# Will this change to a Trainium2 kernel pass its check?

The kernel runs 3 model parts in a row (stable3, qwenmoe, mobilellm) on the 8 cores of one Trainium2 chip. It is written with Tile and Bass and kept as a source tree under src/, which a build step joins into one file. The check builds it, runs it in the instruction-level simulator with the race detector on, and compares the outputs with a reference. The source before the change passes.

## The change

~~~diff
--- a/src/mobilellm/cache.py
+++ b/src/mobilellm/cache.py
@@ -1,27 +1,27 @@
 from src.common.section import Section
 from src.common.transpose import to_columns
-from src.mobilellm.config import E, J, S4, S8, UNITS
-PER_BANK = 9
-BATCHES = UNITS * J // 2 // PER_BANK
+from src.mobilellm.config import E, J, S, UNITS
+SPLIT = 5
 def run(k):
     with Section(k, "m_cache", banks=(6, 7)) as s:
-        read = {}
-        for b in range(BATCHES):
-            read[b % 2] = turn(k, s, b, read.get(b % 2, ()))
-def turn(k, s, b, free):
-    raw, kT = k.stream["m_kraw"], k.buf("m_kT")
-    pair, u = b % 2, b // 2 * PER_BANK
-    ps, done = k.bank(f"m_cache_ps{b}"), []
+        read, turns = [(), ()], 0
+        for block in range(J):
+            for first, last in ((0, SPLIT), (SPLIT, UNITS // 2)):
+                read[turns % 2] = turn(k, s, turns, block, first, last, read[turns % 2])
+                turns += 1
+def turn(k, s, bank, block, first, last, free):
+    raw, kT, n = k.stream["m_kraw"], k.buf("m_kT"), last - first
+    ps, done = k.bank(f"m_cache_ps{bank}"), []
     s.wait("pe", *free)
-    for i in range(PER_BANK):
-        out = ps[:, i, :, :].rearrange("p w s -> p (w s)")
-        mm = to_columns(k, out, raw[:, u + i, pair * 2 * E : (pair + 1) * 2 * E], S8)
+    for i in range(n):
+        at = ((first + i) * J + block) * 2 * E
+        mm = to_columns(k, ps[:, i, :, :].rearrange("p w s -> p (w s)"), raw[:].rearrange("p u f -> p (u f)")[:, at : at + 2 * E], 128)
     turned = s.mark("pe", mm)
     for z, lane in enumerate(("dve", "act")):
+        unit, j = divmod(2 * block + z, J)
         s.wait(lane, turned)
-        at = (pair * 2 + z) * S4
         for w in range(2):
-            copy = k.evac(kT[w * E : (w + 1) * E, u : u + PER_BANK, at : at + S4], ps[z * E : (z + 1) * E, :, w, :], lane)
+            copy = k.evac(kT[w * E : (w + 1) * E, 2 * first + unit : 2 * last : 2, j * S : (j + 1) * S], ps[z * E : (z + 1) * E, 0:n, w, :], lane)
         done.append(s.mark(lane, copy))
     return done
 
--- a/src/mobilellm/config.py
+++ b/src/mobilellm/config.py
@@ -4,7 +4,6 @@
 HALVES = ((0, 5), (5, K))
 STEP = 3
 SEQS = 12
-HALF = SEQS // 2
 KV = 3
 GROUP = 3
 HEADS = KV * GROUP
@@ -16,11 +15,10 @@
 CACHES = SEQS * KV
 UNITS = CACHES // 2
 ROW = 64
-ROWS = ROW + HALF * HEADS
-S4, J = 48, 4
-S8 = 2 * S4
+ROWS = ROW + UNITS * GROUP
+S, J = 64, 3
 SPAN = PAST + 1
-CHUNKS = 6
+CHUNKS = 5
 HEAD_PAIRS = [("q", 0), ("q", 128), ("q", 256), ("q", 384), ("q", 448), ("k", 0), ("k", 64)]
 TURNS = [(0, 0, 4, 0, 2), (1, 0, 4, 1, 2), (1, 4, 1, 8, 1), (0, 5, 1, 9, 1), (1, 5, 2, 10, 1)]
 
--- a/src/mobilellm/mix.py
+++ b/src/mobilellm/mix.py
@@ -1,50 +1,52 @@
 from src.common.transpose import to_columns
 from src.common.views import steps
-from src.mobilellm.config import E, GROUP, HALF, HEADS, J, KV, ROW, ROWS, SEQS, UNITS
+from src.mobilellm.config import E, GROUP, HEADS, J, KV, ROW, ROWS, SEQS, UNITS
 def transpose(k, s, p_done, pn_done):
     p, pn, pT, pnT = k.buf("m_p"), k.buf("m_pn"), k.buf("m_pT"), k.buf("m_pnT")
     s.wait("pe", p_done)
     done = []
-    for h, lane in enumerate(("dve", "act")):
-        ps = k.bank(f"m_pT_ps{h}")
-        for j in range(J // 2):
-            mm = to_columns(k, ps[:, j, :], p[0:ROWS, h * J // 2 + j, :, :].rearrange("m w s -> m (w s)"), ROWS)
+    for h, (lane, js) in enumerate((("dve", slice(0, 2)), ("act", slice(2, J)))):
+        ps, n = k.bank(f"m_pT_ps{h}"), js.stop - js.start
+        for j in range(n):
+            mm = to_columns(k, ps[:, j, :], p[0:ROWS, js.start + j, :, :].rearrange("m w s -> m (w s)"), ROWS)
         s.wait(lane, s.mark("pe", mm))
-        done.append(s.mark(lane, k.evac(pT[:, h * J // 2 : (h + 1) * J // 2, :], ps[:], lane)))
+        done.append(s.mark(lane, k.evac(pT[:, js, :], ps[:, 0:n, :], lane)))
     ps = k.bank("m_pnT_ps")
     s.wait("pe", pn_done)
     s.wait("act", s.mark("pe", to_columns(k, ps[:], pn[0:ROWS, :], ROWS)))
     return done, s.mark("act", k.evac(pnT[:], ps[:], "act"))
 def run(k, s, pT_done, new_done):
-    nc, raw, v, pT, pnT, mix, mixT = k.nc, k.stream["m_vraw"], k.buf("m_v"), k.buf("m_pT"), k.buf("m_pnT"), k.buf("m_mix"), k.buf("m_mixT")
-    ps = k.bank("m_mix_ps")
+    nc, v, pT, pnT, mix, mixT = k.nc, k.buf("m_v"), k.buf("m_pT"), k.buf("m_pnT"), k.buf("m_mix"), k.buf("m_mixT")
+    raw, ps, first = k.stream["m_vraw"], k.bank("m_mix_ps"), True
     s.wait("pe", *pT_done)
-    for u in range(UNITS):
-        b, h = u // KV, u % KV
-        out = steps(ps[:, 0, b, h * GROUP : h * GROUP + 1], (SEQS * HEADS, 2), (HALF * HEADS, 2), (1, GROUP))
-        for pair in range(J // 2):
-            rhs = steps(pT[:, 2 * pair, u * GROUP : u * GROUP + 1], (ROWS, 2), (ROW, 2), (1, GROUP))
-            lhsT = raw[:, u, pair * 2 * E : (pair + 1) * 2 * E]
-            nc.tensor.matmul(out, lhsT, rhs, start=u + pair == 0, stop=False, skip_group_check=True)
+    for i in range(UNITS * J // 2):
+        lhsT = raw[:].rearrange("p u f -> p (u f)")[:, i * 2 * E : (i + 1) * 2 * E]
+        for z in range(2):
+            u, j = divmod(2 * i + z, J)
+            rhs = steps(pT[:, j, u * GROUP : u * GROUP + 1], (ROW, 2), (1, GROUP))
+            nc.tensor.matmul(ps[:, z, u * 2 * GROUP : (u + 1) * 2 * GROUP], lhsT, rhs, start=first, stop=False, skip_group_check=True)
+            first = False
     s.wait("pe", *new_done)
     for h in range(KV):
-        at = slice(h * GROUP, h * GROUP + 1)
-        new = steps(pnT[:, at], (ROW, 2), (HEADS, HALF), (1, GROUP))
-        out = steps(ps[:, 0, 0, at], (HALF * HEADS, 2), (HEADS, HALF), (1, GROUP))
-        mm = nc.tensor.matmul(out, v[:, h, :, :].rearrange("b w e -> b (w e)"), new, start=False, stop=True, skip_group_check=True)
+        for odd in range(2):
+            cache = KV * odd + h
+            row = cache % 2 * ROW + cache // 2 * GROUP
+            new = steps(pnT[:, row : row + 1], (KV * GROUP, SEQS // 2), (1, GROUP))
+            out = steps(ps[:, 0, cache * GROUP : cache * GROUP + 1], (2 * HEADS, SEQS // 2), (1, GROUP))
+            mm = nc.tensor.matmul(out, v[:, h, :, :].rearrange("b w e -> b (w e)"), new, start=False, stop=True, skip_group_check=True)
     mixed = s.mark("pe", mm)
     s.free(raw, mixed)
     for z, lane in enumerate(("dve", "act")):
         s.wait(lane, mixed)
         on = slice(z * 64, (z + 1) * 64)
-        s.wait("pe", s.mark(lane, k.evac(mix[on, :], ps[on, z, :, :].rearrange("p b h -> p (b h)"), lane)))
+        s.wait("pe", s.mark(lane, k.evac(mix[on, :], ps[on, z, :], lane)))
     return fold(k, s, mix, mixT)
 def fold(k, s, mix, mixT):
     ps, table = k.bank("m_fold_ps"), k.const.fold.rearrange("p (z m) -> p z m", z=2)
-    for h in range(KV):
-        to, z = slice(h // 2 * GROUP, (h // 2 + 1) * GROUP), h % 2
-        columns = steps(mix[:, h * GROUP : h * GROUP + 1], (1, GROUP), (HEADS, SEQS))
-        mm = k.nc.tensor.matmul(ps[:, to, :], table[:, z, :], columns, start=h != 1, stop=h != 0)
+    for z in range(2):
+        n = len(range(z, HEADS, 2))
+        columns = steps(mix[:, z : z + 1], (2, n), (HEADS, SEQS))
+        mm = k.nc.tensor.matmul(ps[:, 0:n, :], table[:, z, :], columns, start=z == 0, stop=z == 1, skip_group_check=True)
     s.wait("dve", s.mark("pe", mm))
     return s.mark("dve", k.evac(mixT[:], ps[:], "dve"))
 
--- a/src/mobilellm/out_proj.py
+++ b/src/mobilellm/out_proj.py
@@ -1,10 +1,10 @@
 from src.common.rows import columns
-from src.mobilellm.config import CHUNKS, GROUP, K, STEP
+from src.mobilellm.config import CHUNKS, K, STEP
 def run(k, s, mixT_done):
     wo, mixT, z, half = k.stream["m_wo"], k.buf("m_mixT"), k.buf("m_z"), k.buf("m_half")
     ps = k.bank("m_out_ps")
     s.wait("pe", mixT_done)
-    for n, group in ((128, range(GROUP)), (64, range(GROUP, CHUNKS))):
+    for n, group in ((128, range(CHUNKS - 1)), (64, (CHUNKS - 1,))):
         for j in range(K):
             for c in group:
                 last = c == CHUNKS - 1
--- a/src/mobilellm/plan.py
+++ b/src/mobilellm/plan.py
@@ -1,6 +1,6 @@
 from src.common.stream import Load
 from src.common.types import BF16, F32
-from src.mobilellm.config import BATCH, CHUNKS, E, FC, GROUP, HALVES, HEAD_PAIRS, HEADS, HIDDEN, J, K, KV, ROWS, S4, S8, SEQS, SPAN, STEP, UNITS, WIDTH
+from src.mobilellm.config import BATCH, CACHES, CHUNKS, E, FC, GROUP, HALVES, HEAD_PAIRS, HEADS, HIDDEN, J, K, KV, ROWS, S, SEQS, SPAN, STEP, UNITS, WIDTH
 def buffers(a):
     a.add("m_angle16", (1, 2, 128), BF16, "start", "s_hand")
     a.add("m_angle", (128, 2), F32, "s_hand", "s_hand")
@@ -17,9 +17,9 @@
     a.add("m_v", (SEQS, KV, 2, E), BF16, "m_attn", "m_attn")
     a.add("m_stat", (128, 2), F32, "m_attn", "m_attn")
     a.add("m_e", (128, SPAN), F32, "m_attn", "m_attn")
-    a.add("m_p", (128, J, 2, S4), BF16, "start", "m_attn")
+    a.add("m_p", (128, J, 2, S), BF16, "start", "m_attn")
     a.add("m_pn", (128, SEQS), BF16, "start", "m_attn")
-    a.add("m_pT", (S8, J, ROWS), BF16, "m_attn", "m_attn")
+    a.add("m_pT", (128, J, ROWS), BF16, "m_attn", "m_attn")
     a.add("m_pnT", (SEQS, ROWS), BF16, "m_attn", "m_attn")
     a.add("m_mix", (128, SEQS * HEADS), BF16, "m_attn", "m_attn")
     a.add("m_mixT", (128, CHUNKS, SEQS), BF16, "m_attn", "m_out")
@@ -38,16 +38,16 @@
     banks(a)
 def banks(a):
     a.bank("m_angle_ps", (128, 2), F32, 5)
-    a.bank("m_cache_ps", (128, UNITS // 2, 2, S4), BF16, 6, 7, 6, 7)
+    a.bank("m_cache_ps", (128, 5, 2, S), BF16, 6, 7, 6, 7, 6, 7)
     a.bank("m_ss_ps", (128, SEQS), F32, 5)
     a.bank("m_qk_ps", (128, len(HEAD_PAIRS), SEQS), F32, 6)
-    a.bank("m_turn_ps", (128, HEADS + KV, SEQS), F32, 5)
+    a.bank("m_turn_ps", (128, (GROUP + 1) * CACHES), F32, 5)
     a.bank("m_rv_ps", (SEQS, 1), F32, 2)
     a.bank("m_v_ps", (SEQS, KV * E), F32, 6)
     a.bank("m_scores_ps", (128, SPAN), F32, 4)
-    a.bank("m_pT_ps", (S8, J // 2, ROWS), BF16, 5, 7)
+    a.bank("m_pT_ps", (128, 2, ROWS), BF16, 5, 7)
     a.bank("m_pnT_ps", (SEQS, ROWS), BF16, 3)
-    a.bank("m_mix_ps", (128, 2, SEQS, HEADS), F32, 4)
+    a.bank("m_mix_ps", (128, 2, SEQS * HEADS), F32, 4)
     a.bank("m_fold_ps", (128, CHUNKS, SEQS), F32, 7)
     a.bank("m_out_ps", (128, K, SEQS), F32, 5)
     for i, (lo, hi) in enumerate(HALVES):
@@ -59,13 +59,8 @@
     a.bank("m_y_ps", (128, STEP, BATCH), F32, 4, 5, 6)
     a.bank("m_rows_ps", (BATCH, 128, STEP), F32, 7, 2, 3)
 def cache(k, name):
-    src = k.ins[f"mobilellm_{name}_past"][:, :, :, :].rearrange("b h (s j) e -> s (b h) (j e)", j=J)
-    pieces = []
-    for u in range(0, UNITS, UNITS // 2):
-        for w in range(2):
-            view = lambda t, w=w, u=u: t[w * S4 : (w + 1) * S4, u : u + UNITS // 2, :]
-            pieces.append((view, src[:, w * UNITS + u : w * UNITS + u + UNITS // 2, :]))
-    return [Load(f"m_{name}raw", (S8, UNITS, J * E), BF16, pieces)]
+    src = k.ins[f"mobilellm_{name}_past"][:, :, :, :].rearrange("b h (s j) e -> (b h s) (j e)", j=J).rearrange("(u p) f -> p u f", p=128)
+    return [Load(f"m_{name}raw", (128, UNITS, J * E), BF16, [(lambda t: t[:], src)])]
 def rows(k, name):
     return k.ins[f"mobilellm_{name}"][:, :].rearrange("(s p r) f -> p s r f", p=128, r=STEP)
 def by_step(t):
@@ -75,9 +70,10 @@
 def v(k):
     return [Load("m_wv", (128, K, KV * E), BF16, [(by_step, rows(k, "w_v"))])]
 def out(k):
-    w = k.ins["mobilellm_w_o"][:, :].rearrange("(h g e) d -> h e g d", h=KV, g=GROUP)
-    views = (lambda t: t[0:E, 0:GROUP, :], lambda t: t[E : 2 * E, 0:GROUP, :], lambda t: t[0:E, GROUP:, :])
-    return [Load("m_wo", (128, CHUNKS, WIDTH), BF16, [(view, w[h]) for h, view in enumerate(views)])]
+    w, n = k.ins["mobilellm_w_o"], CHUNKS - 1
+    pairs = (lambda t: t[:, 0:n, :], w[0 : n * 128, :].rearrange("(c p) d -> p c d", p=128))
+    single = (lambda t: t[0:E, n, :], w[n * 128 :, :])
+    return [Load("m_wo", (128, CHUNKS, WIDTH), BF16, [pairs, single])]
 SHAPES = {"gate": (128, K, HIDDEN), "up": (128, K, HIDDEN), "down": (128, FC, WIDTH)}
 def mlp(k):
     return [Load(f"m_w{n}", SHAPES[n], BF16, [(by_step, rows(k, f"w_{n}"))]) for n in SHAPES]
--- a/src/mobilellm/qkv.py
+++ b/src/mobilellm/qkv.py
@@ -3,7 +3,7 @@
 from src.common.norms import inverse_root
 from src.common.types import ACT, ALU
 from src.common.views import steps
-from src.mobilellm.config import E, GROUP, HALF, HEAD_PAIRS, HEADS, K, KV, PAST, ROW, SEQS, TURNS, WIDTH
+from src.mobilellm.config import CACHES, E, GROUP, HEAD_PAIRS, HEADS, K, KV, PAST, ROW, SEQS, TURNS, UNITS, WIDTH
 def norm(k, s, ps_x):
     nc, g = k.nc, columns(k, "mobilellm_g_a")
     k.touch(ps_x)
@@ -32,19 +32,19 @@
     return s.mark("dve", nc.vector.tensor_mul(k.buf("m_qk")[:], ps[:], k.buf("m_r")[:].unsqueeze(1).to_broadcast([128, n, SEQS])))
 def rotate(k, s, qk_done):
     qk, turn, qb, kT = k.buf("m_qk"), k.buf("m_turn"), k.buf("m_qb"), k.buf("m_kT")
-    ps = k.bank("m_turn_ps")
+    ps, keys = k.bank("m_turn_ps"), GROUP * CACHES
     s.wait("pe", qk_done)
     for z, first, pairs, head, step in TURNS:
-        out = steps(ps[:, head, :], (step * SEQS, pairs), (1, SEQS))
+        at, seq = (head, HEADS) if head < HEADS else (keys + head - HEADS, KV)
+        out = steps(ps[:, at : at + 1], (step, pairs), (seq, SEQS))
         mm = k.nc.tensor.matmul(out, turn[:, z, :], qk[:, first : first + pairs, :].rearrange("p c b -> p (c b)"), start=True, stop=True)
     turned, done = s.mark("pe", mm), []
     for w, lane in enumerate(("dve", "act")):
-        on, seqs = slice(w * 64, (w + 1) * 64), slice(w * HALF, (w + 1) * HALF)
+        on = slice(w * 64, (w + 1) * 64)
         s.wait(lane, turned)
-        blocks = steps(qb[on, 0, 0:1], (KV * (128 + GROUP), HALF), (128 + GROUP, KV), (1, GROUP), at=w * ROW)
-        k.evac(blocks, ps[on, 0:HEADS, seqs].rearrange("p (h g) b -> p b h g", g=GROUP), lane)
-        new = kT[on, :, PAST].rearrange("p (b h) -> p b h", h=KV)
-        done.append(s.mark(lane, k.evac(new, ps[on, HEADS:, seqs].rearrange("p h b -> p b h"), lane)))
+        blocks = steps(qb[on, 0, 0:1], (128 + GROUP, UNITS), (1, GROUP), at=w * ROW)
+        k.evac(blocks, steps(ps[on, w * GROUP : w * GROUP + 1], (2 * GROUP, UNITS), (1, GROUP)), lane)
+        done.append(s.mark(lane, k.evac(kT[on, :, PAST], steps(ps[on, keys + w : keys + w + 1], (2, UNITS)), lane)))
     return done
 def values(k, s):
     nc, xg, wv, rv = k.nc, k.buf("m_xg"), k.stream["m_wv"], k.buf("m_rv")
--- a/src/mobilellm/scores.py
+++ b/src/mobilellm/scores.py
@@ -1,6 +1,6 @@
 from src.common.softmax import softmax
 from src.common.types import ALU
-from src.mobilellm.config import HALF, HEADS, J, PAST, ROW, ROWS, SCALE, SPAN, UNITS
+from src.mobilellm.config import GROUP, J, PAST, ROW, ROWS, SCALE, SPAN, UNITS
 def run(k, s, blocks_done, meanwhile):
     nc, qb, kT = k.nc, k.buf("m_qb"), k.buf("m_kT")
     ps = k.bank("m_scores_ps")
@@ -15,7 +15,7 @@
     pn_done = s.mark("pool", nc.gpsimd.tensor_scalar(pn[0:ROWS, :], k.const.new[0:ROWS, :], e[:, PAST:SPAN], stat[:, 0:1], ALU.mult, ALU.mult))
     s.wait("dve", r_done)
     for w in range(2):
-        on = slice(w * ROW, w * ROW + HALF * HEADS)
+        on = slice(w * ROW, w * ROW + UNITS * GROUP)
         past = e[on, 0:PAST].rearrange("m (j s) -> m j s", j=J)
         p_done = s.mark("dve", nc.vector.tensor_scalar(p[on, :, w, :], past, stat[on, 0:1], None, ALU.mult))
     return p_done, pn_done
--- a/src/mobilellm/tables.py
+++ b/src/mobilellm/tables.py
@@ -1,5 +1,5 @@
 import numpy as np
-from src.mobilellm.config import HALF, HEADS, ROW, SEQS
+from src.mobilellm.config import CACHES, GROUP, KV, ROW, SEQS
 def tables():
     turn = np.zeros((128, 2, 2, 128))
     fold = np.zeros((128, 2, 128))
@@ -10,8 +10,8 @@
                 turn[z * 64 + e, z, 1, w * 64 + (e + 32) % 64] = 1 if e < 32 else -1
                 fold[w * 64 + e, z, z * 64 + e] = 1
     new = np.zeros((128, SEQS))
-    for b in range(SEQS):
-        m = ROW * (b // HALF) + b % HALF * HEADS
-        new[m : m + HEADS, b] = 1
+    for cache in range(CACHES):
+        m = cache % 2 * ROW + cache // 2 * GROUP
+        new[m : m + GROUP, cache // KV] = 1
     return {"turn": turn.reshape(128, 512), "new": new, "fold": fold.reshape(128, 256)}
 
~~~

## Review

The change re-lays the MobileLLM key and value caches from 48-position halves to 64-position rows. Which constants does config.py hold before the change, so that shapes can be worked out?

~~~text
$ cat -n src/mobilellm/config.py | sed -n '1,60p'
1	BATCH = 48
2	WIDTH = 1152
3	K = WIDTH // 128
4	HALVES = ((0, 5), (5, K))
5	STEP = 3
6	SEQS = 12
7	HALF = SEQS // 2
8	KV = 3
9	GROUP = 3
10	HEADS = KV * GROUP
11	E = 64
12	PAST = 192
13	HIDDEN = 384
14	FC = HIDDEN // 128
15	SCALE = 0.125
16	CACHES = SEQS * KV
17	UNITS = CACHES // 2
18	ROW = 64
19	ROWS = ROW + HALF * HEADS
20	S4, J = 48, 4
21	S8 = 2 * S4
22	SPAN = PAST + 1
23	CHUNKS = 6
24	HEAD_PAIRS = [("q", 0), ("q", 128), ("q", 256), ("q", 384), ("q", 448), ("k", 0), ("k", 64)]
25	TURNS = [(0, 0, 4, 0, 2), (1, 0, 4, 1, 2), (1, 4, 1, 8, 1), (0, 5, 1, 9, 1), (1, 5, 2, 10, 1)]
~~~

The diff shows parts of plan.py only. Which full list of buffers, lifetimes and PSUM banks does plan.py give, and which tiles share banks 4 to 7?

~~~text
$ cat -n src/mobilellm/plan.py | sed -n '1,80p'
1	from src.common.stream import Load
2	from src.common.types import BF16, F32
3	from src.mobilellm.config import BATCH, CHUNKS, E, FC, GROUP, HALVES, HEAD_PAIRS, HEADS, HIDDEN, J, K, KV, ROWS, S4, S8, SEQS, SPAN, STEP, UNITS, WIDTH
4	def buffers(a):
5	    a.add("m_angle16", (1, 2, 128), BF16, "start", "s_hand")
6	    a.add("m_angle", (128, 2), F32, "s_hand", "s_hand")
7	    a.add("m_turn", (128, 2, 128), BF16, "s_hand", "m_attn")
8	    a.add("m_turn32", (128, 2, 128), F32, "s_hand", "s_hand")
9	    a.add("m_qb", (128, UNITS, 128), BF16, "start", "m_attn")
10	    a.add("m_kT", (128, UNITS, SPAN + 1), BF16, "s_hand", "m_attn")
11	    a.add("m_xg", (128, K, SEQS), BF16, "m_attn", "m_attn")
12	    a.add("m_sq", (128, K, SEQS), BF16, "m_attn", "m_attn")
13	    a.add("m_half", (128, K, SEQS), F32, "m_attn", "m_out")
14	    a.add("m_r", (128, SEQS), F32, "m_attn", "m_attn")
15	    a.add("m_rv", (SEQS, 1), F32, "m_attn", "m_attn")
16	    a.add("m_qk", (128, len(HEAD_PAIRS), SEQS), BF16, "m_attn", "m_attn")
17	    a.add("m_v", (SEQS, KV, 2, E), BF16, "m_attn", "m_attn")
18	    a.add("m_stat", (128, 2), F32, "m_attn", "m_attn")
19	    a.add("m_e", (128, SPAN), F32, "m_attn", "m_attn")
20	    a.add("m_p", (128, J, 2, S4), BF16, "start", "m_attn")
21	    a.add("m_pn", (128, SEQS), BF16, "start", "m_attn")
22	    a.add("m_pT", (S8, J, ROWS), BF16, "m_attn", "m_attn")
23	    a.add("m_pnT", (SEQS, ROWS), BF16, "m_attn", "m_attn")
24	    a.add("m_mix", (128, SEQS * HEADS), BF16, "m_attn", "m_attn")
25	    a.add("m_mixT", (128, CHUNKS, SEQS), BF16, "m_attn", "m_out")
26	    a.add("m_z", (128, K, SEQS), BF16, "m_attn", "m_out")
27	    a.add("m_zs", (128, 8, K, SEQS), BF16, "start", "m_mlp")
28	    a.add("m_h", (128, K, BATCH), BF16, "m_mlp", "m_mlp")
29	    a.add("m_sq3", (128, K, BATCH), BF16, "m_mlp", "m_mlp")
30	    a.add("m_x3", (128, K, BATCH), F32, "m_mlp", "m_finish")
31	    a.add("m_r3", (128, 3, BATCH), F32, "m_mlp", "m_mlp")
32	    a.add("m_t", (128, 3, FC, BATCH), F32, "m_mlp", "m_mlp")
33	    a.add("m_hidT", (128, FC, BATCH), BF16, "m_mlp", "m_mlp")
34	    a.add("m_part", (128, K, BATCH), BF16, "m_mlp", "m_finish")
35	    a.add("m_parts", (128, 8, K, BATCH), BF16, "q_hand", "m_finish")
36	    a.add("m_yT", (128, K, BATCH), BF16, "m_finish", "m_finish")
37	    a.add("m_y", (BATCH, WIDTH), BF16, "m_finish", "m_finish")
38	    banks(a)
39	def banks(a):
40	    a.bank("m_angle_ps", (128, 2), F32, 5)
41	    a.bank("m_cache_ps", (128, UNITS // 2, 2, S4), BF16, 6, 7, 6, 7)
42	    a.bank("m_ss_ps", (128, SEQS), F32, 5)
43	    a.bank("m_qk_ps", (128, len(HEAD_PAIRS), SEQS), F32, 6)
44	    a.bank("m_turn_ps", (128, HEADS + KV, SEQS), F32, 5)
45	    a.bank("m_rv_ps", (SEQS, 1), F32, 2)
46	    a.bank("m_v_ps", (SEQS, KV * E), F32, 6)
47	    a.bank("m_scores_ps", (128, SPAN), F32, 4)
48	    a.bank("m_pT_ps", (S8, J // 2, ROWS), BF16, 5, 7)
49	    a.bank("m_pnT_ps", (SEQS, ROWS), BF16, 3)
50	    a.bank("m_mix_ps", (128, 2, SEQS, HEADS), F32, 4)
51	    a.bank("m_fold_ps", (128, CHUNKS, SEQS), F32, 7)
52	    a.bank("m_out_ps", (128, K, SEQS), F32, 5)
53	    for i, (lo, hi) in enumerate(HALVES):
54	        a.bank(f"m_x3_ps{i}", (128, hi - lo, BATCH), F32, 5 + i)
55	        a.bank(f"m_down_ps{i}", (128, hi - lo, BATCH), F32, 3 + i)
56	    a.bank("m_ss3_ps", (128, BATCH), F32, 2)
57	    a.bank("m_gate_ps", (128, FC, BATCH), F32, 7)
58	    a.bank("m_up_ps", (128, FC, BATCH), F32, 4)
59	    a.bank("m_y_ps", (128, STEP, BATCH), F32, 4, 5, 6)
60	    a.bank("m_rows_ps", (BATCH, 128, STEP), F32, 7, 2, 3)
61	def cache(k, name):
62	    src = k.ins[f"mobilellm_{name}_past"][:, :, :, :].rearrange("b h (s j) e -> s (b h) (j e)", j=J)
63	    pieces = []
64	    for u in range(0, UNITS, UNITS // 2):
65	        for w in range(2):
66	            view = lambda t, w=w, u=u: t[w * S4 : (w + 1) * S4, u : u + UNITS // 2, :]
67	            pieces.append((view, src[:, w * UNITS + u : w * UNITS + u + UNITS // 2, :]))
68	    return [Load(f"m_{name}raw", (S8, UNITS, J * E), BF16, pieces)]
69	def rows(k, name):
70	    return k.ins[f"mobilellm_{name}"][:, :].rearrange("(s p r) f -> p s r f", p=128, r=STEP)
71	def by_step(t):
72	    return t[:].rearrange("p (s r) f -> p s r f", r=STEP)
73	def qk(k):
74	    return [Load(f"m_w{n}", (128, K, heads * E), BF16, [(by_step, rows(k, f"w_{n}"))]) for n, heads in (("q", HEADS), ("k", KV))]
75	def v(k):
76	    return [Load("m_wv", (128, K, KV * E), BF16, [(by_step, rows(k, "w_v"))])]
77	def out(k):
78	    w = k.ins["mobilellm_w_o"][:, :].rearrange("(h g e) d -> h e g d", h=KV, g=GROUP)
79	    views = (lambda t: t[0:E, 0:GROUP, :], lambda t: t[E : 2 * E, 0:GROUP, :], lambda t: t[0:E, GROUP:, :])
80	    return [Load("m_wo", (128, CHUNKS, WIDTH), BF16, [(view, w[h]) for h, view in enumerate(views)])]
~~~

The diff names helper files outside the mobilellm folder. Which files make up the whole of src/, so that the placement, bank and section code can be found?

~~~text
$ wc -l src/*
    1 src/NAME
  206 src/build.py
   37 src/common/arena.py
   43 src/common/consts.py
   15 src/common/exchange.py
   27 src/common/gains.py
   30 src/common/kernel.py
   28 src/common/norms.py
   33 src/common/pipeline.py
    3 src/common/rows.py
   39 src/common/section.py
    8 src/common/softmax.py
   30 src/common/stream.py
   19 src/common/to_first.py
    2 src/common/transpose.py
   32 src/common/turn.py
   11 src/common/types.py
    3 src/common/views.py
   27 src/main.py
   18 src/mobilellm/attention.py
   26 src/mobilellm/cache.py
   25 src/mobilellm/config.py
   20 src/mobilellm/enter.py
   29 src/mobilellm/finish.py
   49 src/mobilellm/mix.py
   69 src/mobilellm/mlp.py
   15 src/mobilellm/out_proj.py
   83 src/mobilellm/plan.py
   59 src/mobilellm/qkv.py
   21 src/mobilellm/scores.py
   16 src/mobilellm/tables.py
   16 src/qwenmoe/config.py
   29 src/qwenmoe/down.py
    9 src/qwenmoe/enter.py
   37 src/qwenmoe/gate_up.py
   34 src/qwenmoe/hand_over.py
   20 src/qwenmoe/norm.py
   49 src/qwenmoe/plan.py
  110 src/schedule.py
   12 src/stable3/config.py
   20 src/stable3/down.py
   26 src/stable3/gate_up.py
   22 src/stable3/hand_over.py
   23 src/stable3/norm.py
   35 src/stable3/plan.py
 1466 total
~~~

Config has PAST 192, UNITS 18, J 4; plan puts m_cache_ps in banks 6 and 7; src/ has an arena.py. How does arena.py place buffers and banks?

~~~text
$ cat -n src/common/arena.py | sed -n '1,37p'
1	from src.common.types import SIZE
2	BANK = 2048
3	BANKS = 8
4	STEP = 32
5	def per_partition(shape, dtype):
6	    n = SIZE[dtype]
7	    for d in shape[1:]:
8	        n *= d
9	    return n
10	class Arena:
11	    def __init__(self, stages, base, limit):
12	        self.order = {name: i for i, name in enumerate(stages)}
13	        self.base, self.limit = base, limit
14	        self.want, self.at, self.psum = {}, {}, {}
15	    def add(self, name, shape, dtype, first, last):
16	        assert name not in self.want, name
17	        span = (self.order[first], self.order[last])
18	        assert span[0] <= span[1], name
19	        size = -(-per_partition(shape, dtype) // STEP) * STEP
20	        self.want[name] = (shape, dtype, span, size)
21	    def bank(self, name, shape, dtype, *numbers):
22	        assert per_partition(shape, dtype) <= BANK and all(0 <= n < BANKS for n in numbers), name
23	        for i, n in enumerate(numbers):
24	            self.psum[name if len(numbers) == 1 else f"{name}{i}"] = (shape, dtype, n)
25	    def solve(self):
26	        placed = []
27	        for name, (_, _, span, size) in sorted(self.want.items(), key=lambda x: (-x[1][3], x[1][2])):
28	            busy = sorted((lo, hi) for lo, hi, s in placed if s[0] <= span[1] and span[0] <= s[1])
29	            at = self.base
30	            for lo, hi in busy:
31	                if at + size <= lo:
32	                    break
33	                at = max(at, hi)
34	            assert at + size <= self.limit, f"{name}: {at + size} bytes of {self.limit}"
35	            self.at[name] = at
36	            placed.append((at, at + size, span))
37	        return max(hi for _, hi, _ in placed)
~~~

The listing showed section.py, imported by cache.py in the diff. Which waits and semaphore counts do Section.wait, mark and free create, and what does the section order at its start and end?

~~~text
$ cat -n src/common/section.py | sed -n '1,39p'
1	from src.common.arena import BANK
2	from src.common.types import F32, LANES
3	class Section:
4	    def __init__(self, k, name, banks=()):
5	        self.k, self.name, self.numbers, self.banks = k, name, banks, {}
6	        self.counts, self.seen, self.done, self.freed = {}, {}, {}, set()
7	    def __enter__(self):
8	        self.k.touched, self.k.section = {}, self
9	        self.block = self.k.tc.tile_critical(name=self.name, done=self.done)
10	        self.block.__enter__()
11	        self.banks = {n: self.k.touch(self.k.psum.tile([128, 512], F32, name=f"{self.name}{n}", offset=n * BANK)) for n in self.numbers}
12	        return self
13	    def view(self, n, shape, dtype):
14	        view, size = self.banks[n][0 : shape[0], :], 1
15	        view = view.bitcast(dtype) if dtype != F32 else view
16	        for d in shape[1:]:
17	            size *= d
18	        names = "abcd"[: len(shape) - 1]
19	        return view[:, 0:size].rearrange(f"p ({' '.join(names)}) -> p {' '.join(names)}", **dict(zip(names, shape[1:])))
20	    def mark(self, lane, inst):
21	        inst.then_inc(self.k.lanes[lane], 1)
22	        self.counts[lane] = self.counts.get(lane, 0) + 1
23	        return lane, self.counts[lane]
24	    def wait(self, lane, *marks):
25	        for other, n in marks:
26	            if self.seen.get((lane, other), 0) < n:
27	                getattr(self.k.nc, LANES[lane]).wait_ge(self.k.lanes[other], n)
28	                self.seen[lane, other] = n
29	    def free(self, tile, *marks):
30	        self.freed.add(id(tile))
31	        for lane, n in marks:
32	            self.done.setdefault((self.k.lanes[lane], n), []).append(tile)
33	    def __exit__(self, *error):
34	        if not error[0]:
35	            for lane, n in self.counts.items():
36	                rest = [tile for tile in self.k.touched.values() if id(tile) not in self.freed]
37	                self.done.setdefault((self.k.lanes[lane], n), []).extend(rest)
38	        self.k.touched = self.k.section = None
39	        return self.block.__exit__(*error)
~~~

The diff rewrites part of qkv.py. What are the remaining lines, above all who reads m_turn_ps?

~~~text
$ cat -n src/mobilellm/qkv.py | sed -n '1,59p'
1	from src.common.gains import columns
2	from src.common.pipeline import accumulate
3	from src.common.norms import inverse_root
4	from src.common.types import ACT, ALU
5	from src.common.views import steps
6	from src.mobilellm.config import E, GROUP, HALF, HEAD_PAIRS, HEADS, K, KV, PAST, ROW, SEQS, TURNS, WIDTH
7	def norm(k, s, ps_x):
8	    nc, g = k.nc, columns(k, "mobilellm_g_a")
9	    k.touch(ps_x)
10	    xg = s.mark("dve", nc.vector.tensor_mul(k.buf("m_xg")[:], ps_x[:], g.unsqueeze(2).to_broadcast([128, K, SEQS])))
11	    s.wait("act", xg)
12	    sq = s.mark("act", nc.scalar.activation(k.buf("m_sq")[:], ps_x[:], ACT.Square))
13	    half = s.mark("act", nc.scalar.mul(k.buf("m_half")[:], ps_x[:], 0.5))
14	    s.free(ps_x, half)
15	    return xg, sq
16	def products(k, s, xg_done, sq_done):
17	    nc, xg, sq, n = k.nc, k.buf("m_xg"), k.buf("m_sq"), len(HEAD_PAIRS)
18	    ps, ps_ss = k.bank("m_qk_ps"), k.bank("m_ss_ps")
19	    s.wait("pe", xg_done)
20	    for c, (name, at) in enumerate(HEAD_PAIRS):
21	        w = k.stream[f"m_w{name}"]
22	        mm = accumulate(k, ps[:, c, :], [(w[:, j, at : at + 128], xg[:, j, :]) for j in range(K)])
23	        if c == 0:
24	            s.wait("pe", sq_done)
25	            total = s.mark("pe", accumulate(k, ps_ss[:], [(k.const.ones[:], sq[:, j, :]) for j in range(K)]))
26	        if c == n - 1 or HEAD_PAIRS[c + 1][0] != name:
27	            read = s.mark("pe", mm)
28	            s.free(w, read)
29	    s.wait("act", total)
30	    r = inverse_root(k, s, k.buf("m_r")[:], ps_ss[:], WIDTH)
31	    s.wait("dve", read, r)
32	    return s.mark("dve", nc.vector.tensor_mul(k.buf("m_qk")[:], ps[:], k.buf("m_r")[:].unsqueeze(1).to_broadcast([128, n, SEQS])))
33	def rotate(k, s, qk_done):
34	    qk, turn, qb, kT = k.buf("m_qk"), k.buf("m_turn"), k.buf("m_qb"), k.buf("m_kT")
35	    ps = k.bank("m_turn_ps")
36	    s.wait("pe", qk_done)
37	    for z, first, pairs, head, step in TURNS:
38	        out = steps(ps[:, head, :], (step * SEQS, pairs), (1, SEQS))
39	        mm = k.nc.tensor.matmul(out, turn[:, z, :], qk[:, first : first + pairs, :].rearrange("p c b -> p (c b)"), start=True, stop=True)
40	    turned, done = s.mark("pe", mm), []
41	    for w, lane in enumerate(("dve", "act")):
42	        on, seqs = slice(w * 64, (w + 1) * 64), slice(w * HALF, (w + 1) * HALF)
43	        s.wait(lane, turned)
44	        blocks = steps(qb[on, 0, 0:1], (KV * (128 + GROUP), HALF), (128 + GROUP, KV), (1, GROUP), at=w * ROW)
45	        k.evac(blocks, ps[on, 0:HEADS, seqs].rearrange("p (h g) b -> p b h g", g=GROUP), lane)
46	        new = kT[on, :, PAST].rearrange("p (b h) -> p b h", h=KV)
47	        done.append(s.mark(lane, k.evac(new, ps[on, HEADS:, seqs].rearrange("p h b -> p b h"), lane)))
48	    return done
49	def values(k, s):
50	    nc, xg, wv, rv = k.nc, k.buf("m_xg"), k.stream["m_wv"], k.buf("m_rv")
51	    ps_r, ps = k.bank("m_rv_ps"), k.bank("m_v_ps")
52	    r = s.mark("pe", nc.tensor.matmul(ps_r[:], k.buf("m_r")[0:1, :], k.buf("one")[0:1, :], start=True, stop=True))
53	    v = s.mark("pe", accumulate(k, ps[:], [(xg[:, j, :], wv[:, j, :]) for j in range(K)]))
54	    s.free(wv, v)
55	    s.wait("act", r)
56	    r = s.mark("act", k.evac(rv[:], ps_r[:], "act"))
57	    s.wait("dve", v, r)
58	    twice = ps[:].rearrange("b (h e) -> b h e", h=KV).unsqueeze(2).to_broadcast([SEQS, KV, 2, E])
59	    return s.mark("dve", nc.vector.tensor_scalar(k.buf("m_v")[:], twice, rv[:, 0:1], None, ALU.mult))
~~~

The diff shows two hunks of scores.py. What are the remaining lines, so that the position order of the softmax and the new key column can be compared with the new cache layout?

~~~text
$ cat -n src/mobilellm/scores.py | sed -n '1,21p'
1	from src.common.softmax import softmax
2	from src.common.types import ALU
3	from src.mobilellm.config import HALF, HEADS, J, PAST, ROW, ROWS, SCALE, SPAN, UNITS
4	def run(k, s, blocks_done, meanwhile):
5	    nc, qb, kT = k.nc, k.buf("m_qb"), k.buf("m_kT")
6	    ps = k.bank("m_scores_ps")
7	    s.wait("pe", *blocks_done)
8	    for u in range(UNITS):
9	        mm = nc.tensor.matmul(ps[:], qb[:, u, :], kT[:, u, 0:SPAN], start=u == 0, stop=u == UNITS - 1)
10	    s.wait("dve", s.mark("pe", mm))
11	    meanwhile(s)
12	    e, p, pn, stat = k.buf("m_e")[0:ROWS, :], k.buf("m_p"), k.buf("m_pn"), k.buf("m_stat")[0:ROWS, :]
13	    e_done, r_done = softmax(k, s, e, ps[0:ROWS, :], stat, SCALE)
14	    s.wait("pool", e_done, r_done)
15	    pn_done = s.mark("pool", nc.gpsimd.tensor_scalar(pn[0:ROWS, :], k.const.new[0:ROWS, :], e[:, PAST:SPAN], stat[:, 0:1], ALU.mult, ALU.mult))
16	    s.wait("dve", r_done)
17	    for w in range(2):
18	        on = slice(w * ROW, w * ROW + HALF * HEADS)
19	        past = e[on, 0:PAST].rearrange("m (j s) -> m j s", j=J)
20	        p_done = s.mark("dve", nc.vector.tensor_scalar(p[on, :, w, :], past, stat[on, 0:1], None, ALU.mult))
21	    return p_done, pn_done
~~~

The helper steps decides strides. What does views.py define?

~~~text
$ grep -rnE . src/common/views.py
1:import concourse.bass as bass
2:def steps(view, *dims, at=0):
3:    return bass.AP(view.tensor, view.offset + at, [list(view.ap[0]), *map(list, dims)])
~~~

The diff calls to_columns with a last argument of 128 instead of S8. What does that argument select?

~~~text
$ grep -rnE . src/common/transpose.py
1:def to_columns(k, out, block, rows):
2:    return k.nc.tensor.transpose(out, block, k.const.ident[0:rows, 0:rows])
~~~

Hazards: arena offsets behind the smaller m_pT and m_mixT, an unstopped fold column, zeroing of m_p. The diff changes the loop of out_proj.py by group only. Which partitions and chunks does the rest of that function read, and where do start and stop fall?

~~~text
$ cat -n src/mobilellm/out_proj.py | sed -n '1,15p'
1	from src.common.rows import columns
2	from src.mobilellm.config import CHUNKS, GROUP, K, STEP
3	def run(k, s, mixT_done):
4	    wo, mixT, z, half = k.stream["m_wo"], k.buf("m_mixT"), k.buf("m_z"), k.buf("m_half")
5	    ps = k.bank("m_out_ps")
6	    s.wait("pe", mixT_done)
7	    for n, group in ((128, range(GROUP)), (64, range(GROUP, CHUNKS))):
8	        for j in range(K):
9	            for c in group:
10	                last = c == CHUNKS - 1
11	                mm = k.nc.tensor.matmul(ps[:, j, :], wo[0:n, c, columns(j, STEP)], mixT[0:n, c, :], start=j + c == 0, stop=last, skip_group_check=True)
12	    out = s.mark("pe", mm)
13	    s.free(wo, out)
14	    s.wait("dve", out)
15	    s.mark("dve", k.nc.vector.tensor_add(z[:], ps[:], half[:]))
~~~

out_proj.py reads 128 partitions of early chunks and 64 of late ones. Buffers m_p, m_pn and m_qb live from stage start and hold zeros outside their blocks. Does enter.py of mobilellm clear the whole of each tile?

~~~text
$ cat -n src/mobilellm/enter.py | sed -n '1,20p'
1	from src.common.types import ALU
2	def load(k):
3	    for i, name in enumerate(("cos", "sin")):
4	        k.nc.gpsimd.dma_start(k.buf("m_angle16")[:, i, :], k.ins[f"mobilellm_{name}"][:, :].unsqueeze(1).to_broadcast([1, 4, 32]))
5	    for name in ("m_qb", "m_p", "m_pn"):
6	        k.nc.gpsimd.memset(k.buf(name)[:], 0.0)
7	def rotation(k):
8	    nc, a16, turn, t32 = k.nc, k.buf("m_angle16"), k.buf("m_turn"), k.buf("m_turn32")
9	    ps = k.bank("m_angle_ps")
10	    for i in range(2):
11	        nc.tensor.matmul(ps[:, i : i + 1], a16[:, i, :], k.const.ones[0:1, 0:1], start=True, stop=True)
12	    angle = k.buf("m_angle")
13	    k.evac(angle[:], ps[:], "dve")
14	    masks = k.const.turn.rearrange("p (z s e) -> p z s e", z=2, s=2)
15	    nc.gpsimd.tensor_scalar(t32[:], masks[:, :, 0, :], angle[:, 0:1], None, ALU.mult)
16	    for z in range(2):
17	        nc.vector.scalar_tensor_tensor(turn[:, z, :], masks[:, z, 1, :], angle[:, 1:2], t32[:, z, :], ALU.mult, ALU.add)
18	def clear(k):
19	    k.nc.gpsimd.memset(k.buf("m_parts")[:], 0.0)
20	    k.nc.gpsimd.memset(k.buf("q_y1")[:], 0.0)
~~~

Enter.py zeroes whole m_qb, m_p and m_pn. Open: does k.const.ident span 128 by 128, which to_columns now slices with 128?

~~~text
$ cat -n src/common/consts.py | sed -n '1,43p'
1	import ml_dtypes
2	import numpy as np
3	from src.common.norms import EPS
4	from src.common.types import BF16, CORES, F32
5	OWN = 12
6	def tables():
7	    p = np.arange(128)
8	    sums = (p[:, None] % OWN == np.arange(OWN)[None, :]) * (p[:, None] < 9 * OWN)
9	    return {"ident": np.eye(128), "sums": sums}
10	def picks():
11	    t, i, core = np.arange(8 * OWN)[None, :, None], np.arange(OWN)[None, None, :], np.arange(CORES)[:, None, None]
12	    return t == OWN * (core // 2) + i
13	def buffers(a, extra):
14	    a.add("consts", (128, sum(t.shape[1] for t in (tables() | extra).values())), BF16, "start", "end")
15	    a.add("picks", (8 * OWN, OWN), BF16, "start", "end")
16	    a.add("ones", (128, 128), BF16, "start", "end")
17	    a.add("ones32", (128, 128), F32, "start", "q_gate_up")
18	    a.add("one", (128, 1), F32, "start", "end")
19	    a.add("eps", (128, 1), F32, "start", "end")
20	class Consts:
21	    def __init__(self, k, extra):
22	        self.k, self.at = k, {}
23	        named = tables() | extra
24	        data = np.concatenate([named[n] for n in named], axis=1).astype(ml_dtypes.bfloat16)
25	        table = k.nc.inline_tensor(data, name="ones_and_zeros")
26	        k.nc.scalar.dma_start(k.buf("consts")[:], table[:, :])
27	        for name, value in (("ones", 1.0), ("ones32", 1.0), ("one", 1.0), ("eps", EPS)):
28	            k.nc.vector.memset(k.buf(name)[:], value)
29	        at = 0
30	        for n in named:
31	            self.at[n] = (at, at + named[n].shape[1])
32	            at += named[n].shape[1]
33	        rows = k.nc.inline_tensor(picks().astype(ml_dtypes.bfloat16), name="row_picks")
34	        k.nc.gpsimd.dma_start(k.buf("picks")[:], rows[k.ds(k.pid, 1), :, :].rearrange("o t i -> (o t) i"))
35	    def __getattr__(self, name):
36	        lo, hi = self.at[name]
37	        return self.k.buf("consts")[:, lo:hi]
38	    @property
39	    def ones(self):
40	        return self.k.buf("ones")
41	    @property
42	    def pick_pair(self):
43	        return self.k.buf("picks")[:]
~~~

Consts.py builds ident as np.eye(128). In cache.py, dve and act write interleaved kT blocks whose address ranges overlap while elements do not. Whether the race detector treats interleaved SBUF strides by element was not shown. Does the changed kernel pass the check?

## Verdict

1. The change stores each cache as 128 rows (parity w, s) by 18 units by 3x64, with cache = 2u + w, and moves tables, query blocks, mix and w_o to that order.
2. Key turns: offset ((first+i)*3+block)*128 selects e-blocks 2*block and 2*block+1 of a unit pair; divmod(2*block+z, 3) gives their unit and j. Each turn waits for the dve and act reads of two turns before, in the same bank. The lanes read different partition halves.
3. Rotate: columns b*9+head and 108+b*3+h match the reads (6, 18) and (2, 18).
4. Mix: rows 64*(cache%2)+3*(cache//2) match the new table. One start comes first. Each z half is taken from its own partitions, and fold puts head 2c+z in chunk c, as w_o does. m_p is zeroed whole (enter.py 5-6).
5. Arena: m_pT and m_mixT shrink; solve() keeps overlapping lifetimes apart.
6. Open: reading fold chunk 4, which gets no stop (the old mix likewise read its second half unstopped); strided act and dve writes of m_kT. Each likely holds. The weightiest risk, wrong index mapping, comes out correct.

Forecast: passes.

## The check

~~~text
tile_stack_stable3_qwenmoe_mobilellm.py: 43 modules, 1300 lines
Relative error of output 0 in the simulator: 3.004e-03
Relative error of output 1 in the simulator: 4.413e-03
Relative error of output 2 in the simulator: 5.865e-03
1 passed
~~~

## What the pass rests on

The run passed: relative errors are 3.004e-03, 4.413e-03 and 5.865e-03. That does not show which order carried it. The key cache now takes six turns through banks 6 and 7 instead of four. Is the wait of pe on the copies of two turns before the thing that keeps the banks safe?

In src/mobilellm/cache.py the line s.wait("pe", *free) makes pe wait for the dve and act copies of two turns before, which read the same PSUM bank, 6 or 7. Turns 2 to 5 write these banks again inside one section, where order comes from explicit waits. Without the line, pe issues the transposes of turn 2 into bank 6 with no order against the copies of turn 0, so the race detector should report a conflict between pe and dve or act in that bank.

~~~diff
--- a/src/mobilellm/cache.py
+++ b/src/mobilellm/cache.py
@@ -12,7 +12,6 @@
 def turn(k, s, bank, block, first, last, free):
     raw, kT, n = k.stream["m_kraw"], k.buf("m_kT"), last - first
     ps, done = k.bank(f"m_cache_ps{bank}"), []
-    s.wait("pe", *free)
     for i in range(n):
         at = ((first + i) * J + block) * 2 * E
         mm = to_columns(k, ps[:, i, :, :].rearrange("p w s -> p (w s)"), raw[:].rearrange("p u f -> p (u f)")[:, at : at + 2 * E], 128)
~~~

Data race: the race detector should stop the run in section m_cache, with pe writing bank 6 or 7 while a dve or act copy of two turns before reads it, likely as PsumBankConflict or RaceCondition.

~~~text
tile_stack_stable3_qwenmoe_mobilellm.py: 43 modules, 1299 lines
E   concourse.bass_interp.WorkerRaceCondition: Worker process crashed during simulation: 1 (exit code 1), 2 (exit code 1), 3 (exit code 1), 4 (exit code 1), 5 (exit code 1), 6 (exit code 1), 7 (exit code 1), 8 (exit code 1)
E   Worker 1 raised bass_rust.PsumBankConflict: PSUM bank conflict (core 0): DVE READ(m_cache6_720) and the earlier PE WRITE(m_cache6_720) both use PSUM bank 6, partitions 0-31, and nothing orders them: the earlier instruction is PE instruction #416 and engine DVE is only synchronized with PE instructions through #410. Two engines may not access one 2048-byte PSUM bank within the same 32-partition quadrant at the same time, reads included and whether or not their bytes overlap (here partitions 0-127 on PE and 0-63 on DVE): the bank is one single-ported RAM per partition and the hardware does not arbitrate. On trn2 the NEFF runs to completion and NRT reports TRAINIUM_NC_ERROR_TYPE_PSUM_COLLISION (NRT_EXEC_COMPLETED_WITH_ERR, code 1004), a colliding read can return corrupted data and a colliding Activation or DVE write is mostly dropped; measured for every pairing of a PE write, an Activation read or write and a DVE read or write in one block, clean across quadrants and across banks. Order the two with a semaphore wait, or put them on different banks. (neuron-cc's scheduler fences such
E   Prior Instruction I-745 :  PE Matmult out=[dt.bfloat16@m_cache6_720_set+128:[[1024, 128], [1, 128]]] in=[dt.bfloat16@consts_117_set:[[920, 128], [1, 128]], dt.bfloat16@m_kraw_693_set+512:[[3456, 128], [1, 128]]] start_tensor_calc=True stop_tensor_calc=True is_transpose=True tile_size=(128, 128) tile_position=(0, 0)  layer=timed_kernel
E   Current Instruction I-729 : DVE TensorCopy wait:S[lane_pe]>=19 out=[dt.bfloat16@m_kT_722_set:[[3492, 64], [388, 5], [1, 64]]] in=[dt.bfloat16@m_cache6_720_set:[[1024, 64], [128, 5], [1, 64]]]  layer=timed_kernel
E   Prior WRITE AP: PhysicalAccessPattern(ap=[[1024, 128], [1, 128]], offset=128, dtype=dt.bfloat16, dynamic_ap_info=None, memref='m_cache6_720', memsetref='m_cache6_720_set', shape_register=None, bass_ap=None)
E   Current READ AP: PhysicalAccessPattern(ap=[[1024, 64], [128, 5], [1, 64]], offset=0, dtype=dt.bfloat16, dynamic_ap_info=None, memref='m_cache6_720', memsetref='m_cache6_720_set', shape_register=None, bass_ap=None)
E   Prior Instruction Traceback:
E     File "test_sim_stack_stable3_qwenmoe_mobilellm.py", line 1161, in test_tile_stack_stable3_qwenmoe_mobilellm
E       _rtest()
E     File "test_sim_stack_stable3_qwenmoe_mobilellm.py", line 867, in test_tile_stack_stable3_qwenmoe_mobilellm
E       _ret = tile_stack_stable3_qwenmoe_mobilellm_kernel(tc, ins, outs)
E     File "src/main.py:27, in tile_stack_stable3_qwenmoe_mobilellm_kernel
E       schedule__run(tc, ins, outs)
E     File "src/schedule.py:45, in schedule__run
E       schedule__stable3(k)
E     File "src/schedule.py:71, in schedule__stable3
E       mobilellm_cache__run(k)
E     File "src/mobilellm/cache.py:10, in mobilellm_cache__run
E       read[turns % 2] = mobilellm_cache__turn(k, s, turns, block, first, last, read[turns % 2])
E     File "src/mobilellm/cache.py:17, in mobilellm_cache__turn
E       mm = common_transpose__to_columns(k, ps[:, i, :, :].rearrange("p w s -> p (w s)"), raw[:].rearrange("p u f -> p (u f)")[:, at : at + 2 * mobilellm_config__E], 128)
E     File "src/common/transpose.py:2, in common_transpose__to_columns
E       return k.nc.tensor.transpose(out, block, k.const.ident[0:rows, 0:rows])
E   Current Instruction Traceback:
E     File "test_sim_stack_stable3_qwenmoe_mobilellm.py", line 1161, in test_tile_stack_stable3_qwenmoe_mobilellm
E       _rtest()
E     File "test_sim_stack_stable3_qwenmoe_mobilellm.py", line 867, in test_tile_stack_stable3_qwenmoe_mobilellm
E       _ret = tile_stack_stable3_qwenmoe_mobilellm_kernel(tc, ins, outs)
E     File "src/main.py:27, in tile_stack_stable3_qwenmoe_mobilellm_kernel
E       schedule__run(tc, ins, outs)
E     File "src/schedule.py:45, in schedule__run
E       schedule__stable3(k)
E     File "src/schedule.py:71, in schedule__stable3
E       mobilellm_cache__run(k)
E     File "src/mobilellm/cache.py:10, in mobilellm_cache__run
E       read[turns % 2] = mobilellm_cache__turn(k, s, turns, block, first, last, read[turns % 2])
E     File "src/mobilellm/cache.py:23, in mobilellm_cache__turn
E       copy = k.evac(kT[w * mobilellm_config__E : (w + 1) * mobilellm_config__E, 2 * first + unit : 2 * last : 2, j * mobilellm_config__S : (j + 1) * mobilellm_config__S], ps[z * mobilellm_config__E : (z + 1) * mobilellm_config__E, 0:n, w, :], lane)
E     File "src/common/kernel.py:29, in evac
E       return self.nc.vector.tensor_copy(out, in_)
E   (The other workers' errors are in this exception's `raised`, and on stderr.)
1 failed
~~~

## Why

In src/mobilellm/cache.py the changed kernel takes six turns through PSUM banks 6 and 7. From the third turn on, s.wait("pe", *free) holds pe until the dve and act copies of two turns before, out of the same bank, have been marked on their lane semaphores. The changed kernel passed. With that line alone removed, the run failed with PsumBankConflict in bank 6, partitions 0-31, between a PE transpose into m_cache6 and a DVE copy from it into m_kT. This isolates the wait. The new cache layout, the arena offsets and the fold were not isolated by a run of their own.

In these runs, m_cache held where pe waited for the copies of two turns before in the same bank, and failed where that wait was gone.

Read before the verdict: src/mobilellm/config.py:1-60, src/mobilellm/plan.py:1-80, src/common/arena.py:1-37, src/common/section.py:1-39, src/mobilellm/qkv.py:1-59, src/mobilellm/scores.py:1-21, src/mobilellm/out_proj.py:1-15, src/mobilellm/enter.py:1-20, src/common/consts.py:1-43.
